# Will this change to a Trainium2 kernel pass its check?

The kernel runs 3 model parts in a row (fastc, vitl, phimoe) on the 8 cores of one Trainium2 chip. It is written with Tile and Bass and kept as a source tree under src/, which a build step joins into one file. The check builds it, runs it in the instruction-level simulator with the race detector on, and compares the outputs with a reference. The source before the change passes.

## The change

~~~diff
--- a/src/common/section.py
+++ b/src/common/section.py
@@ -62,10 +62,6 @@
         if self.ahead is not None:
             self._touches()
         order = in_order(self.tasks, self.name)
-        import os
-        if os.environ.get("SHOW") == self.name:
-            for x in order: print("T %7.2f %7.2f %-7s %5d %s" % (x.end - x.cost, x.end, x.engine, x.prio, getattr(x.emit, "__qualname__", "")[:70]))
-        if os.environ.get("SHOW"): print("SECTION", self.name, "%.1f" % max(t.end for t in order), {e: "%.1f" % sum(t.cost for t in order if t.engine == e) for e in ENGINES})
         order = order if self.warm is None else self._fill(order)
         sems, counts, done = self.env.semaphores.next(), dict.fromkeys(ENGINES, 0), {}
         for t in order:
--- a/src/phimoe/heads.py
+++ b/src/phimoe/heads.py
@@ -1,21 +1,21 @@
 from src.common.base import ALU, P
 from src.phimoe import config as c
 def project(env, cols, n, banks):
-    nc, h = env.nc, env.tile("ph_h")
-    wide = lambda name: cols(name).unsqueeze(2).to_broadcast([P, c.K, c.HALF])
-    twice = n.unsqueeze(1).to_broadcast([P, 2, c.KY, c.HALF])
-    nc.vector.tensor_tensor(h[:].rearrange("p (i k) b -> p i k b", i=2), twice, wide("g_a").rearrange("p (i k) b -> p i k b", i=2), ALU.mult)
-    nc.vector.tensor_tensor(h[:], h[:], wide("b_a"), ALU.add)
+    nc, h = env.nc, [env.arena.tile("ph_h", i) for i in range(2)]
+    for i in range(2):
+        wide = lambda name: cols(name)[:, c.KY * i : c.KY * i + c.KY].unsqueeze(2).to_broadcast([P, c.KY, c.HALF])
+        nc.vector.tensor_tensor(h[i][:], n, wide("g_a"), ALU.mult)
+        nc.vector.tensor_tensor(h[i][:], h[i][:], wide("b_a"), ALU.add)
     wq = [env.stream.take(f"phimoe_q{i}") for i in range(2)]
     wkv = env.stream.take("phimoe_kv")
     ps = env.bank(banks[0], [c.GROUP + 1, c.HALF])
     for g in range(c.GROUP + 1):
         for k in range(c.K):
             w = wq[k // 8][:, k % 8, g * P : g * P + P] if g < c.GROUP else wkv[:, 0, k, :]
-            nc.tensor.matmul(ps[:, g, :], w, h[:, k, :], start=k == 0, stop=k == c.K - 1)
+            nc.tensor.matmul(ps[:, g, :], w, h[k // c.KY][:, k % c.KY, :], start=k == 0, stop=k == c.K - 1)
     pv = env.bank(banks[1], [P])
     for k in range(c.K):
-        nc.tensor.matmul(pv[: c.HALF, :], h[:, k, :], wkv[:, 1, k, :], start=k == 0, stop=k == c.K - 1)
+        nc.tensor.matmul(pv[: c.HALF, :], h[k // c.KY][:, k % c.KY, :], wkv[:, 1, k, :], start=k == 0, stop=k == c.K - 1)
     sin, other, q, k, v = (env.tile(f"ph_{t}") for t in ("sin", "other", "q", "k", "v"))
     nc.vector.tensor_scalar_mul(other[:64], ps[64:], sin[64:])
     nc.vector.tensor_scalar_mul(other[64:], ps[:64], sin[:64])
--- a/src/phimoe/plan.py
+++ b/src/phimoe/plan.py
@@ -9,7 +9,7 @@
     "ph_n": ((1024,), BF16, "ptok", "ptok"),
     "ph_send": ((8, c.KY, c.HALF), BF16, "ptok", "ptok"),
     "ph_got": ((8, c.KY * c.HALF), BF16, "e4", "patt"),
-    "ph_h": ((c.K, c.HALF), BF16, "patt", "patt"),
+    "ph_h": ((2, c.KY, c.HALF), BF16, "patt", "patt"),
     "ph_sin": ((1,), F32, "att", "patt"),
     "ph_ones": ((1,), F32, "att", "patt"),
     "ph_v": ((c.HEAD,), BF16, "patt", "patt"),
~~~

## Review

The diff replaces one tile ph_h, obtained through env.tile, by two tiles obtained through env.arena.tile("ph_h", i), and reshapes its entry in src/phimoe/plan.py. Which lines of src/ name ph_h, arena.tile or a tile method, and where are these functions defined?

~~~text
$ grep -rnE 'ph_h\b|arena\.tile|def tile|class Arena|heads\.project|env\.arena|project\(' src
src/main.py:16:def tile_stack_fastc_vitl_phimoe_kernel(tc, ins, outs):
src/vitl/mlp.py:37:    hid = [env.arena.tile("mlp_hid", i) for i in range(8)]
src/vitl/attention.py:20:        parts, squared = heads.project_squared(sec, env, n, (4, 5, 6, 7), squares, -2.0)
src/vitl/attention.py:25:        made = [*heads.project(sec, env, n, (4, 5, 6, 7), -2.0), *rows_added]
src/vitl/attention.py:37:    values = heads.project_values(sec, env, n, (5, 7), 1.4, [bound.spread] if bounded else [])
src/vitl/heads.py:16:def project(sec, env, n, banks, prio):
src/schedule.py:126:            q, k, v = ph.project(env, cols["p_cols"], env.tile("ph_got")[:, 7, :].rearrange("p (k b) -> p k b", k=pc.KY), (1, 2))
src/common/section.py:23:        arena, (flying, late) = self.env.arena, self.ahead
src/common/section.py:24:        names = {id(t): n for n, t in arena.tiles.items()}
src/common/arena.py:24:class Arena:
src/common/arena.py:33:    def tile(self, name, part=None):
src/common/stream.py:23:        slot = env.arena.tile("ring", i) if i < SLOTS else env.arena.tile("late_ring", i - SLOTS)
src/common/env.py:20:        self.tile, self.bank = arena.tile, arena.bank
src/common/env.py:24:        self.zeros, self.spot = arena.tile("zeros"), arena.tile("spot")
src/common/env.py:27:        self.ident, self.ident32, self.minus_half, self.mean = (arena.tile(n) for n in ("ident", "ident32", "minus_half", "mean512"))
src/phimoe/plan.py:12:    "ph_h": ((c.K, c.HALF), BF16, "patt", "patt"),
src/phimoe/heads.py:3:def project(env, cols, n, banks):
src/phimoe/heads.py:4:    nc, h = env.nc, env.tile("ph_h")
src/fastc/first.py:14:    fh.project(sec, env, two, rot, env.tile("w_heads"), out, [*ready, *turned], ((0, 1, 2), (3, 4), (6, 0), (5,)))
src/fastc/heads.py:16:def project(sec, env, cols, rot, w, h, h_ready, banks):
~~~

The grep showed Arena.tile at src/common/arena.py:33, bound as env.tile at src/common/env.py:20, and mlp_hid at src/vitl/mlp.py:37 as another tile taken in parts. How does arena.tile place a tile, what does the part argument do to size, offset and lifetime, and is a tile cached on a later request?

~~~text
$ cat -n src/common/arena.py | sed -n '1,80p'
1	import concourse.bass as bass
2	from concourse import mybir
3	from src.common.base import F32, P
4	LIMIT, BANK = 204 * 1024, 2048
5	def size_of(shape, dtype):
6	    n = mybir.dt.size(dtype)
7	    for s in shape:
8	        n *= s
9	    return -(-n // 32) * 32
10	def pack(entries, stages):
11	    index = {s: i for i, s in enumerate(stages)}
12	    span = {name: (index[e[2]], index[e[3]], size_of(*e[:2])) for name, e in entries.items()}
13	    at = {}
14	    for name in sorted(span, key=lambda n: (-span[n][2], span[n][0], n)):
15	        first, last, size = span[name]
16	        taken = sorted((at[o], at[o] + span[o][2]) for o in at if span[o][0] <= last and first <= span[o][1])
17	        place = 0
18	        for lo, hi in taken:
19	            if lo - place >= size:
20	                break
21	            place = max(place, hi)
22	        at[name] = place
23	    return at, max(at[n] + span[n][2] for n in at)
24	class Arena:
25	    def __init__(self, tc, stack, stages, plans):
26	        self.entries = {name: entry for plan in plans for name, entry in plan.items()}
27	        assert len(self.entries) == sum(len(p) for p in plans), "a name is planned twice"
28	        self.tiles = {}
29	        self.at, self.top = pack(self.entries, stages)
30	        assert self.top <= LIMIT, f"the plan takes {self.top} bytes of {LIMIT}"
31	        self.sbuf = stack.enter_context(tc.tile_pool(name="arena", bufs=1))
32	        self.psum = stack.enter_context(tc.tile_pool(name="banks", bufs=1, space=bass.MemoryType.PSUM))
33	    def tile(self, name, part=None):
34	        shape, dtype = self.entries[name][:2]
35	        if part is not None:
36	            offset, label = self.at[name] + part * size_of(shape[1:], dtype), f"{name}{part}"
37	            return self.sbuf.tile([P, *shape[1:]], dtype, name=label, tag=label, offset=offset)
38	        if name not in self.tiles:
39	            self.tiles[name] = self.sbuf.tile([P, *shape], dtype, name=name, tag=name, offset=self.at[name])
40	        return self.tiles[name]
41	    def meet(self, a, b):
42	        (lo, hi), (low, high) = ((self.at[n], self.at[n] + size_of(*self.entries[n][:2])) for n in (a, b))
43	        return lo < high and low < hi
44	    def bank(self, first, shape, dtype=F32):
45	        return self.psum.tile([P, *shape], dtype, name=f"bank{first}", tag=f"bank{first}_{size_of(shape, dtype)}", offset=first * BANK)
~~~

The grep also showed the call of ph.project at src/schedule.py:126, which passes a slice of ph_got as n. In which section does this call stand, and which instructions surround it?

~~~text
$ cat -n src/schedule.py | sed -n '85,150p'
85	        n_all, n_mine = env.tile("n_all"), env.tile("n_mine")
86	        with exchange(env, ("repeat", [(n_all[:], n_mine[:], "R p f -> S p R f")])) as x:
87	            tail(env, cols, mix_all, env.tile("edge"), taps)
88	            landed = x.send()
89	            tail_end(env, cols["v_cols"])
90	            stream.ahead("vitl_up7")
91	            landed()
92	        marker = mark(env, n_all)
93	        stream.ahead("phimoe_kv", marker)
94	        base = env.tile("v_base")
95	        for i in range(2):
96	            part = slice(512 * i, 512 * i + 512)
97	            nc.gpsimd.tensor_tensor(base[:, part], env.tile("y0_b")[:], env.tile("vitl_b_o")[:, part], mybir.AluOpType.add)
98	        got, send = env.tile("vmix_all"), env.tile("vmix_send")
99	        y0 = nc.dram_tensor("y0_all", [fc.T, fc.D], send.dtype)
100	        with exchange(env, ("repeat", finish.moves(env, y0)), ("rearrange", [(got[:], send[:].rearrange("p (s t) -> p s t", s=8), "R p S f -> S p R f")])) as x:
101	            stored = x.send(0)
102	            def ahead(sec):
103	                pk.keys(sec, env, (4, 5), -20)
104	                return vh.prepare(sec, env, -20)
105	            va.attend(env, n_all, ahead)
106	            bound.redo(env, "v_at", lambda: va.attend(env, n_all))
107	            landed = x.send(1)
108	            stored()
109	            landed()
110	        marker = mark(env, got)
111	        token_moves = [(env.tile("ph_got")[:], env.tile("ph_send")[:].rearrange("p s k b -> p s (k b)"), "R p S f -> S p R f")]
112	        with exchange(env, ("rearrange", token_moves), ("repeat", vo.moves(env, 0)), ("repeat", vo.moves(env, 1))) as x:
113	            stream.ahead("phimoe_o0", marker)
114	            second_layer_rest(env, cols, got)
115	            store = lambda: nc.sync.dma_start(env.outs[0][:, :], y0[:, :], max_dma_last_dim=4096)
116	            on_first(env, store, marker, "the store would hold up the mix")
117	            first_stored = x.send(1)
118	            pt.tokens(env, [env.tile(f"y1_{lo // 512}")[:, lo % 512 : lo % 512 + hi - lo] for lo, hi in vitl.PIECES], (0, 1))
119	            landed = x.send(0)
120	            pt.keep_busy(env, 7, 12)
121	            first_stored()
122	            landed(hold=True)
123	            x.send(2)()
124	        on_first(env, lambda: vo.store(env, 0), mark(env, env.tile("ph_got")), "the store would hold up the tokens")
125	        with exchange(env, ("repeat", po.moves(env))) as x:
126	            q, k, v = ph.project(env, cols["p_cols"], env.tile("ph_got")[:, 7, :].rearrange("p (k b) -> p k b", k=pc.KY), (1, 2))
127	            w = pa.weights(env, q, k, env.tile("ph_keys"), (3, 4, 5))
128	            po.part(env, pa.mix(env, w, v, (6, 3)), 7)
129	            landed = x.send()
130	            po.residual(env, 5)
131	            pt.keep_busy(env, 7, 8)
132	            landed()
133	        on_first(env, lambda: vo.store(env, 1), mark(env, env.tile("ph_parts")), "the store would hold up the parts")
134	        po.finish(env, (0, 1, 2, 3, 4, 6))
~~~

The grep showed the plan entry of ph_h at src/phimoe/plan.py:12, with the lifetime patt to patt. Which tiles of the phimoe plan share that phase, and what shapes are declared there?

~~~text
$ cat -n src/phimoe/plan.py | sed -n '1,60p'
1	from src.common.base import BF16, F32
2	from src.phimoe import config as c
3	ROWS = c.HALF * c.GROUP
4	PLAN = {
5	    "ph_keys": ((c.HALF, c.CACHE), BF16, "e3", "patt"),
6	    "own_mask": ((c.HALF,), F32, "start", "patt"),
7	    "y1_all0": ((8, 512), BF16, "e4", "pout"),
8	    "y1_all1": ((8, 512), BF16, "e4", "pout"),
9	    "ph_n": ((1024,), BF16, "ptok", "ptok"),
10	    "ph_send": ((8, c.KY, c.HALF), BF16, "ptok", "ptok"),
11	    "ph_got": ((8, c.KY * c.HALF), BF16, "e4", "patt"),
12	    "ph_h": ((c.K, c.HALF), BF16, "patt", "patt"),
13	    "ph_sin": ((1,), F32, "att", "patt"),
14	    "ph_ones": ((1,), F32, "att", "patt"),
15	    "ph_v": ((c.HEAD,), BF16, "patt", "patt"),
16	    "ph_other": ((c.GROUP + 1, c.HALF), F32, "patt", "patt"),
17	    "ph_q": ((c.HALF, c.GROUP), BF16, "patt", "patt"),
18	    "ph_k": ((c.HALF,), BF16, "patt", "patt"),
19	    "ph_cols": ((2, ROWS), F32, "patt", "patt"),
20	    "ph_prod": ((c.HALF, c.GROUP), F32, "patt", "patt"),
21	    "ph_low": ((2,), F32, "patt", "patt"),
22	    "ph_p": ((c.CACHE + 1,), BF16, "patt", "patt"),
23	    "ph_own": ((c.HALF,), BF16, "patt", "patt"),
24	    "ph_inv": ((ROWS,), F32, "patt", "patt"),
25	    "ph_w": ((3, ROWS), BF16, "patt", "patt"),
26	    "ph_mix": ((c.HALF, c.GROUP), BF16, "patt", "patt"),
27	    "ph_part": ((c.D // 128 * c.HALF,), BF16, "patt", "pout"),
28	    "ph_parts": ((8, c.D // 128 * c.HALF), BF16, "patt", "pout"),
29	    "ph_x": ((1024,), BF16, "patt", "pout"),
30	    "ph_xcols": ((2, c.KY, c.HALF), BF16, "patt", "pout"),
31	    "ph_y": ((c.D // 128, 2, c.HALF), BF16, "pout", "pout"),
32	    "y2": ((c.D,), BF16, "pout", "pout"),
33	}
~~~

The entries show pack placing by whole size and lifetime, and Arena.tile with a part placing at an offset from the entry, uncached and absent from arena.tiles; the call stands inside the exchange at src/schedule.py:125. The hazards are shared bytes of the two parts, a lost wait on ph_got or ph_h, and index bounds. What do all uses of h in project, including its rear half, look like?

~~~text
$ cat -n src/phimoe/heads.py | sed -n '1,60p'
1	from src.common.base import ALU, P
2	from src.phimoe import config as c
3	def project(env, cols, n, banks):
4	    nc, h = env.nc, env.tile("ph_h")
5	    wide = lambda name: cols(name).unsqueeze(2).to_broadcast([P, c.K, c.HALF])
6	    twice = n.unsqueeze(1).to_broadcast([P, 2, c.KY, c.HALF])
7	    nc.vector.tensor_tensor(h[:].rearrange("p (i k) b -> p i k b", i=2), twice, wide("g_a").rearrange("p (i k) b -> p i k b", i=2), ALU.mult)
8	    nc.vector.tensor_tensor(h[:], h[:], wide("b_a"), ALU.add)
9	    wq = [env.stream.take(f"phimoe_q{i}") for i in range(2)]
10	    wkv = env.stream.take("phimoe_kv")
11	    ps = env.bank(banks[0], [c.GROUP + 1, c.HALF])
12	    for g in range(c.GROUP + 1):
13	        for k in range(c.K):
14	            w = wq[k // 8][:, k % 8, g * P : g * P + P] if g < c.GROUP else wkv[:, 0, k, :]
15	            nc.tensor.matmul(ps[:, g, :], w, h[:, k, :], start=k == 0, stop=k == c.K - 1)
16	    pv = env.bank(banks[1], [P])
17	    for k in range(c.K):
18	        nc.tensor.matmul(pv[: c.HALF, :], h[:, k, :], wkv[:, 1, k, :], start=k == 0, stop=k == c.K - 1)
19	    sin, other, q, k, v = (env.tile(f"ph_{t}") for t in ("sin", "other", "q", "k", "v"))
20	    nc.vector.tensor_scalar_mul(other[:64], ps[64:], sin[64:])
21	    nc.vector.tensor_scalar_mul(other[64:], ps[:64], sin[:64])
22	    for out, part in ((q[:].rearrange("p b g -> p g b"), slice(0, c.GROUP)), (k[:].unsqueeze(1), slice(c.GROUP, c.GROUP + 1))):
23	        nc.vector.scalar_tensor_tensor(out, ps[:, part, :], cols("cos"), other[:, part, :], ALU.mult, ALU.add)
24	    nc.scalar.copy(v[: c.HALF], pv[: c.HALF, :])
25	    return q, k, v
~~~

The plan lines gave the ph_h shape through c.K, c.KY and c.HALF, without values, and the diff slices cols("g_a") and cols("b_a"). What are these constants, and who else uses the tiles registry of the arena?

~~~text
$ grep -rnE '^(K|KY|HALF|GROUP|D|HEAD|CACHE|K, |KY, |HALF, )|[^A-Z]KY[^A-Z].*= |p_cols|g_a|b_a\b|\.tiles\b|SHOW|def cols' src
src/vitl/config.py:4:K, KY = 8, 4
src/vitl/config.py:21:    return [(n, plain(ins["vitl_" + n])) for n in ("g_a", "b_a", "b_q", "b_k", "b_v", "g_m", "b_m", "b_up")]
src/vitl/fold.py:7:        first = lambda k=k: nc.vector.tensor_scalar_mul(top[:, 0, :], w[:, k, :], cols("g_a", k))
src/vitl/fold.py:9:        then = lambda k=k: nc.vector.scalar_tensor_tensor(out[:, k, :], w[:, k + c.KY, :], cols("g_a", k + c.KY), top[:, 0, :], ALU.mult, ALU.add)
src/vitl/fold.py:14:    rounded = sec.add("vector", 0.1, lambda: nc.vector.tensor_copy(b[:], cols("b_a")), [], [b, cols.tile])
src/schedule.py:43:    for name in ("f_three", "v_cols", "p_cols"):
src/schedule.py:71:            for i, name in enumerate(("f_three", "v_cols", "p_cols")):
src/schedule.py:126:            q, k, v = ph.project(env, cols["p_cols"], env.tile("ph_got")[:, 7, :].rearrange("p (k b) -> p k b", k=pc.KY), (1, 2))
src/common/section.py:24:        names = {id(t): n for n, t in arena.tiles.items()}
src/common/section.py:66:        if os.environ.get("SHOW") == self.name:
src/common/section.py:68:        if os.environ.get("SHOW"): print("SECTION", self.name, "%.1f" % max(t.end for t in order), {e: "%.1f" % sum(t.cost for t in order if t.engine == e) for e in ENGINES})
src/common/base.py:6:GROUPS = [list(range(CORES))]
src/common/arena.py:28:        self.tiles = {}
src/common/arena.py:38:        if name not in self.tiles:
src/common/arena.py:39:            self.tiles[name] = self.sbuf.tile([P, *shape], dtype, name=name, tag=name, offset=self.at[name])
src/common/arena.py:40:        return self.tiles[name]
src/common/stream.py:6:        self.env, self.loads, self.order, self.tiles, self.slots = env, dict(loads), [k for k, _ in loads], {}, {}
src/common/stream.py:13:        while key not in self.tiles:
src/common/stream.py:14:            name = self.order[len(self.tiles)]
src/common/stream.py:32:        self.tiles[key], self.slots[key] = view, slot
src/common/stream.py:34:        return self.tiles[key]
src/common/attention.py:17:        self.sec, self.env, self.tiles, self.scale = sec, env, tiles, scale
src/common/attention.py:66:        for step, r in enumerate(range(0, self.tiles, group)):
src/common/attention.py:85:                        flags = {"start": ends == (0, 0), "stop": ends == (self.tiles - 1, n - 1)}
src/common/attention.py:92:            self.clock = base + cost * self.tiles / group
src/phimoe/config.py:4:HALF, K, KY = 16, 16, 8
src/phimoe/config.py:22:    return [("cos", pair("phimoe_cos")), ("sin", pair("phimoe_sin"))] + [(n, plain(ins["phimoe_" + n])) for n in ("g_a", "b_a")]
src/phimoe/heads.py:7:    nc.vector.tensor_tensor(h[:].rearrange("p (i k) b -> p i k b", i=2), twice, wide("g_a").rearrange("p (i k) b -> p i k b", i=2), ALU.mult)
src/phimoe/heads.py:8:    nc.vector.tensor_tensor(h[:], h[:], wide("b_a"), ALU.add)
src/program.py:7:    return [("f_zero", zero, "start"), ("f_one", one, "f1"), ("f_two", two, "tail"), ("f_three", three, "tail"), ("v_cols", vc.vectors(ins), "vout"), ("p_cols", pc.vectors(ins), "patt")]
src/fastc/first.py:11:    write = scaled(sec, env, out, n, two("g_a"), two("b_a"), [two.tile])
src/fastc/config.py:4:K = D // 128
src/fastc/config.py:37:    groups.append([(n, plain(v(n))) for n in ("g_a", "b_a", "b_o", "g_c", "b_c")])
src/fastc/tail.py:14:    pk.prepare(sec, env, cols["p_cols"])
~~~

Arena.tile passes an explicit offset and a tag to the tile method of a pool at src/common/arena.py:37 and 39. Where in the library is that offset handled?

~~~text
$ grep -rnE 'offset: int|offset=None|overlap|def tile\(|class TilePool|def release' lib/concourse
(library or docs, not printed)
~~~

With KY 8, K 16, HALF 16 and BF16, the parts take 256 bytes each, together the 512 of the old entry, so pack sees the same size. All matmul indices k // 8, k % 8 stay inside. The library grep pointed to tile_rust.pyi:111-174, which was not read. The diff also deletes a local import os in section.py: does any remaining line of that file need it?

~~~text
$ cat -n src/common/section.py | sed -n '1,80p'
1	from src.common.tasks import DRAIN, ENGINES, Task, in_order
2	ZEROS = 0.22
3	class Section:
4	    def __init__(self, env, name, warm=None):
5	        self.env, self.name, self.tasks, self.banks, self.users, self.ahead = env, name, [], {}, {}, None
6	        self.warm = None if warm is None else self.bank(warm)
7	    def bank(self, first, width=512):
8	        if first not in self.banks:
9	            self.banks[first] = self.env.bank(first, [width])
10	        return self.banks[first]
11	    def _zeros(self, bank=None):
12	        zeros, out = self.env.zeros, self.warm if bank is None else bank
13	        return self.env.nc.tensor.matmul(out[:, :512], zeros[:, :128], zeros[:], start=True, stop=True)
14	    def idle(self, count, bank, width=512):
15	        for _ in range(count):
16	            self.zeros_task(self.bank(bank, width), -9)
17	    def preload(self, func):
18	        spot = self.env.spot
19	        self.add("scalar", 1.3, lambda: self.env.nc.scalar.activation(spot[:1], spot[:1], func), [], [spot], -9)
20	    def touch(self, flying=(), late=()):
21	        self.ahead = (flying, late)
22	    def _touches(self):
23	        arena, (flying, late) = self.env.arena, self.ahead
24	        names = {id(t): n for n, t in arena.tiles.items()}
25	        for engine in ("scalar", "vector"):
26	            used = {id(t): t for task in self.tasks if task.engine == engine for t in task.uses}
27	            named = [t for i, t in used.items() if i in names and names[i] not in late and not any(arena.meet(names[i], f) for f in flying)]
28	            tiles = [t for t in named if not names[id(t)].startswith("spot")]
29	            tiles += [t for t in self.banks.values() if id(t) in used]
30	            run, spot, source = getattr(self.env.nc, engine), self.env.tile(f"spot_{engine}"), self.env.minus_half
31	            def wait(run=run, spot=spot, tiles=tiles, engine=engine):
32	                run.clobber_nop([run.lower_ap(t[:]) for t in tiles])
33	                return run.memset(spot[:1], 0.0) if engine == "vector" else run.copy(spot[:1], source[:1])
34	            self.add(engine, 1.0, wait, [], [*tiles, spot, *([] if engine == "vector" else [source])], -8)
35	    def zeros_task(self, bank, prio, at=0.0):
36	        self.add("tensor", ZEROS, lambda: self._zeros(bank), [], [self.env.zeros], prio, fills=bank, at=at)
37	    def _fill(self, order):
38	        out, end = [], None
39	        for t in order:
40	            if t.engine == "tensor":
41	                start = t.end - t.cost
42	                gap = start - end if end is not None else 0.0
43	                gap -= DRAIN
44	                if gap > 0.5:
45	                    for _ in range(min(int((gap - 0.25) / 0.24), int(1.9 * gap + 1), 16)):
46	                        out.append(Task("tensor", ZEROS, self._zeros, (), [self.warm, self.env.zeros], 0))
47	                end = t.end
48	            out.append(t)
49	        return out
50	    def add(self, engine, cost, emit, after=(), uses=(), prio=None, fills=None, drains=None, at=0.0):
51	        drains = [] if drains is None else drains if isinstance(drains, list) else [drains]
52	        banks = [*drains, *([] if fills is None else [fills])]
53	        if fills is not None:
54	            users = self.users.setdefault(id(fills), [])
55	            after, users[:] = [*after, *users], []
56	        task = Task(engine, cost, emit, after, [*uses, *banks], len(self.tasks) if prio is None else prio, at)
57	        for bank in banks:
58	            self.users.setdefault(id(bank), []).append(task)
59	        self.tasks.append(task)
60	        return task
61	    def run(self):
62	        if self.ahead is not None:
63	            self._touches()
64	        order = in_order(self.tasks, self.name)
65	        import os
66	        if os.environ.get("SHOW") == self.name:
67	            for x in order: print("T %7.2f %7.2f %-7s %5d %s" % (x.end - x.cost, x.end, x.engine, x.prio, getattr(x.emit, "__qualname__", "")[:70]))
68	        if os.environ.get("SHOW"): print("SECTION", self.name, "%.1f" % max(t.end for t in order), {e: "%.1f" % sum(t.cost for t in order if t.engine == e) for e in ENGINES})
69	        order = order if self.warm is None else self._fill(order)
70	        sems, counts, done = self.env.semaphores.next(), dict.fromkeys(ENGINES, 0), {}
71	        for t in order:
72	            counts[t.engine] += 1
73	            t.count = counts[t.engine]
74	            for tile in t.uses:
75	                done.setdefault(id(tile), (tile, {}))[1][t.engine] = t.count
76	        keys = {(sems[e], n): [] for e, n in counts.items() if n}
77	        for tile, last in done.values():
78	            for e, n in last.items():
79	                keys.setdefault((sems[e], n), []).append(tile)
80	        engine = lambda e: getattr(self.env.nc, e)
~~~

The last grep did not show what the p_cols reader returns, though src/schedule.py:43 and 71 fetch it and callers use .tile and calls on it. Where is the class of this reader, with its call method?

~~~text
$ grep -rnE '__call__|class Cols|class Col|class |self\.tile\b|\.tile\(\[|_h[01]\b|return .*cols|Scheduler|schedul|TileContext|import os|os\.environ' src
src/main.py:2:from src import program, schedule
src/main.py:20:        arena = Arena(tc, stack, schedule.STAGES, plans)
src/main.py:23:        schedule.run(env)
src/schedule.py:61:    with env.tc.manual_schedule(engines=ORDERED):
src/common/section.py:3:class Section:
src/common/section.py:65:        import os
src/common/section.py:66:        if os.environ.get("SHOW") == self.name:
src/common/section.py:68:        if os.environ.get("SHOW"): print("SECTION", self.name, "%.1f" % max(t.end for t in order), {e: "%.1f" % sum(t.cost for t in order if t.engine == e) for e in ENGINES})
src/common/arena.py:24:class Arena:
src/common/arena.py:37:            return self.sbuf.tile([P, *shape[1:]], dtype, name=label, tag=label, offset=offset)
src/common/arena.py:39:            self.tiles[name] = self.sbuf.tile([P, *shape], dtype, name=name, tag=name, offset=self.at[name])
src/common/arena.py:45:        return self.psum.tile([P, *shape], dtype, name=f"bank{first}", tag=f"bank{first}_{size_of(shape, dtype)}", offset=first * BANK)
src/common/semaphores.py:2:class Semaphores:
src/common/stream.py:4:class Stream:
src/common/bound.py:17:class Bound:
src/common/bound.py:21:        self.shift = self.tile = shift = env.tile(f"{name}_shift")
src/common/columns.py:8:class Columns:
src/common/columns.py:11:        self.raw, self.tile = env.tile(f"{name}_raw"), env.tile(name)
src/common/columns.py:28:        return sec.add("vector", 0.25, lambda: nc.vector.tensor_copy(self.tile[:], out), [made], [self.tile], 900, drains=ps)
src/common/columns.py:33:        nc.vector.tensor_copy(self.tile[:], ps[:, :rows])
src/common/columns.py:34:    def __call__(self, key, k=None):
src/common/columns.py:36:        return self.tile[:, start : start + n] if k is None else self.tile[:, start + k : start + k + 1]
src/common/env.py:17:class Env:
src/common/env.py:20:        self.tile, self.bank = arena.tile, arena.bank
src/common/attention.py:9:class Head:
src/common/attention.py:11:        self.q, self.k, self.v, self.row, self.tile, self.span, self.pieces, self.after, self.index = q, k, v, row, tile, span, pieces, list(after), index
src/common/attention.py:15:class Attention:
src/common/exchange.py:3:class Exchange:
src/common/tasks.py:3:class Task:
src/build.py:43:class Module:
src/build.py:112:            self.edit(n.lineno, line.index(n.name.encode(), line.index(b"class " if isinstance(n, ast.ClassDef) else b"def ", n.col_offset) + 4), n.name, self.prefix + n.name)
src/program.py:7:    return [("f_zero", zero, "start"), ("f_one", one, "f1"), ("f_two", two, "tail"), ("f_three", three, "tail"), ("v_cols", vc.vectors(ins), "vout"), ("p_cols", pc.vectors(ins), "patt")]
src/fastc/conv.py:53:        return sec.add("scalar", 0.36, silu, [first], [n_tile, out, cols.tile])
~~~

A split h lets the first k // 8 half of the matmuls become ready sooner than the second half, and wq at src/phimoe/heads.py:14 splits likewise; a further hazard is interleaved PSUM accumulation groups. Which pages tell whether Tile may reorder instructions of one engine, and how overlapping tiles at explicit offsets wait?

~~~text
$ grep -rnE 'reorder|program order|explicit offset|offset=|overlapping tile|same bytes|releases? (the|its)|accumulation group|has_written|priority' docs
(library or docs, not printed)
~~~

The Columns call at src/common/columns.py:34-36 returns a two-dimensional view of the tile, and the whole-src grep showed the import os and os.environ lines only in the deleted block. The last grep pointed to docs/trainium-docs/programming-models/02-tile.md:48-65. What exactly does a first write of a tile at an explicit offset wait for?

~~~text
$ cat -n docs/trainium-docs/programming-models/02-tile.md | sed -n '25,95p'
(library or docs, not printed)
~~~

The grep also showed env.tc.manual_schedule(engines=ORDERED) at src/schedule.py:61, which bears on whether the matmuls of src/phimoe/heads.py:12-18 can interleave. Which engines does ORDERED hold, and which stages stand in STAGES, the list that decides the lifetime of ph_h?

~~~text
$ cat -n src/schedule.py | sed -n '18,84p'
18	from src.phimoe import heads as ph
19	from src.phimoe import keys as pk
20	from src.phimoe import output as po
21	from src.phimoe import tokens as pt
22	from src.program import vectors
23	from src.vitl import attention as va
24	from src.vitl import config as vitl
25	from src.vitl import heads as vh
26	from src.vitl import output as vo
27	from src.vitl.rest import second_layer_rest
28	STAGES = ("start", "f1", "e1", "att", "e2", "tail", "e3", "vatt", "e4", "vout", "ptok", "patt", "pout")
29	ORDERED = {mybir.EngineType.PE, mybir.EngineType.Activation, mybir.EngineType.DVE, mybir.EngineType.Pool}
30	def begin(env, cols):
31	    nc, sync = env.nc, env.nc.sync
32	    cols["f_zero"].load(nc.gpsimd)
33	    env.load_identity(nc.gpsimd)
34	    env.stream.ahead("fastc_f1up0")
35	    rows, pid = inputs.load_tokens(env, sync, nc.scalar)
36	    env.pid = pid
37	    nc.scalar.activation(env.spot[:1], env.spot[:1], ACT.Silu)
38	    env.stream.ahead("fastc_f1down1")
39	    raw = inputs.load_tables(env, sync, pid)
40	    cols["f_two"].load(sync)
41	    env.stream.ahead("fastc_v")
42	    cols["f_one"].load(nc.gpsimd)
43	    for name in ("f_three", "v_cols", "p_cols"):
44	        cols[name].load(sync)
45	    for name in ("vitl_b_o", "vitl_b_down"):
46	        spread(env, name, sync)
47	    pa.load_mask(env, sync)
48	    bound.load(env, sync)
49	    zeros, bank = env.zeros, env.bank(7, [512])
50	    def warm(count):
51	        for _ in range(count):
52	            nc.tensor.matmul(bank[:], zeros[:, :128], zeros[:], start=True, stop=True)
53	    h, base = start.first_norm(env, cols["f_zero"], cols["f_one"], rows, (1, 2), warm)
54	    fh.constants(env)
55	    gather.load_ones(env, nc.gpsimd)
56	    nc.gpsimd.memset(env.tile("rot")[:], 0.0)
57	    return h, base, raw, gather.prepare(env)
58	def run(env):
59	    nc, stream = env.nc, env.stream
60	    cols = {name: Columns(env, name, specs) for name, specs, _ in vectors(env.ins)}
61	    with env.tc.manual_schedule(engines=ORDERED):
62	        h, base, raw, (q, k, values) = begin(env, cols)
63	        moves = gather.moves(env, q, k, values)
64	        with exchange(env, ("rearrange", moves)) as x:
65	            first_half(env, cols, h, base, raw)
66	            x.send()()
67	        marker = mark(env, q)
68	        stream.ahead("fastc_f2down1", marker)
69	        mix_send, mix_all, taps = env.tile("mix_send"), env.tile("mix_all"), env.tile("taps")
70	        with exchange(env, ("rearrange", [(mix_all[: fc.HEAD], mix_send[: fc.HEAD], "R p S f -> S p R f")])) as x:
71	            for i, name in enumerate(("f_three", "v_cols", "p_cols")):
72	                cols[name].turn(i)
73	            def background(sec):
74	                two, three, sums = cols["f_two"], cols["f_three"], []
75	                center_biases(sec, env, (two, three), 7, 800, 8.0)
76	                center(sec, env, "fastc_o", 810, 10.0, sums)
77	                center(sec, env, "fastc_pw2", 820, 11.5, sums)
78	                _, bias = fold(sec, env, two, three, "pw1", ["fastc_pw1"], 7, 850, 15.0)
79	                conv.halved_bias(sec, env, bias)
80	            fa.attend(env, q, k, values, cols["f_two"], background)
81	            bound.redo(env, "f_at", lambda: fa.attend(env, q, k, values, cols["f_two"]))
82	            x.send()()
83	        marker = mark(env, mix_all)
84	        stream.ahead("vitl_up1", marker)
~~~

The Tile page says that the first write at an explicit offset waits for the last uses of tiles written earlier on those bytes. STAGES holds patt as twelfth stage, and ORDERED holds PE, Activation, DVE and Pool, so the lines show these in the manual set; how Tile honours it was not read. The waits on stream, exchange and keep_busy stay unread. Does the changed kernel pass the check?

## Verdict

1. The change splits ph_h into two tiles of KY columns, splits each of the two vector operations that write h in two, and deletes debug prints. The grep for import os and os.environ showed src/common/section.py:65-68 alone, so nothing printed needs the import.
2. Memory: each part takes 8*16*2 = 256 bytes, placed at 0 and 256 of the entry by src/common/arena.py:36. The entry stays 512 bytes. The parts do not overlap. ph_got (e4 to patt) shares stage patt with ph_h, so pack separates the source from both.
3. Waits: before, one tile at an explicit offset waited for earlier users of its bytes. Now each part does, by 02-tile.md:48. Each part is requested once, before its first write.
4. Values: n is [P, 8, 16] from src/schedule.py:126. Part i takes columns 8i to 8i+7, a plain slice of the view at src/common/columns.py:36. Matmuls read part k // 8, column k % 8, the same elements in the same order, with the same BF16 rounding.
5. Heaviest risk: matmuls of the first half ready early could interleave accumulation groups in one bank. src/schedule.py:61 names PE in manual_schedule, so PE likely keeps source order and stalls at k = 8. The scheduler code was not read, so this is open but weighs little.
6. The exchange and stream code was not read; the diff leaves their calls unchanged. This also stays open, and a pass is likely.

Forecast: passes.

## The check

~~~text
tile_stack_fastc_vitl_phimoe.py: 49 modules, 1940 lines
Relative error of output 0 in the simulator: 4.699e-03
Relative error of output 1 in the simulator: 5.434e-03
Relative error of output 2 in the simulator: 6.196e-03
1 passed
~~~

## What the pass rests on

The changed kernel passed, with relative errors between 4.699e-03 and 6.196e-03 in the three outputs. The passing result did not show which order PE kept. The byte placement of the two parts, 0 and 256 from the entry, is the buffer choice under test. Does the kernel fail when the second part is placed on the bytes of the first?

The second part has 256 bytes of its own, set by part * size_of(shape[1:], dtype) at src/common/arena.py:36. Placed on the first part's bytes, its first write on the vector engine must wait for the last read of the first part, which is a matmul of the pv loop. That matmul stands on PE behind the matmuls of g = 0, of which the one with k = 8 already reads the second part. The vector write and that matmul should then wait on each other, and the build's scheduler likely reports a deadlock.

~~~diff
--- a/src/phimoe/heads.py
+++ b/src/phimoe/heads.py
@@ -1,7 +1,7 @@
 from src.common.base import ALU, P
 from src.phimoe import config as c
 def project(env, cols, n, banks):
-    nc, h = env.nc, [env.arena.tile("ph_h", i) for i in range(2)]
+    nc, h = env.nc, [env.arena.tile("ph_h", 0) for i in range(2)]
     for i in range(2):
         wide = lambda name: cols(name)[:, c.KY * i : c.KY * i + c.KY].unsqueeze(2).to_broadcast([P, c.KY, c.HALF])
         nc.vector.tensor_tensor(h[i][:], n, wide("g_a"), ALU.mult)
~~~

A deadlock at the build is likely: Tile's scheduler should find the second part waiting for the release of the first part's slot, while a matmul that reads the second part stands ahead of the first part's last reader on PE.

~~~text
tile_stack_fastc_vitl_phimoe.py: 49 modules, 1940 lines
E   concourse.bass_interp.DeadlockException: Deadlock detected!
E   Tile ph_h0_4622 (needed by I-4625, InstTensorTensor from src/phimoe/heads.py:7) is waiting for a slot of tag 'ph_h0' (without tag= or offset=, a tile's tag is its name) of pool 'arena' (bufs=1); all of that tag's slots are held by ph_h0_4621.
E   If the tiles on a line above must be live at the same time, raise bufs= for their tag or give some of them another tag.
E   If tiles on the same bytes must be live at the same time, give one of them other bytes, for example with offset= or a larger ring window.
Core 0 deadlocked waiting for tile slot ph_h0_4622 (space=SB, bytes=32768, tag=Some("ph_h0_arena_95")) in I-4625
(cores stuck: [0]; every core's waits and its program are in check.log)
1 failed
~~~

## Why

In src/phimoe/heads.py, project fills two halves of ph_h, and src/common/arena.py:36 gives each half its own label and 256 bytes inside the 512-byte entry. The matmuls of g = 0 read both halves, and the later pv loop reads both again, so both are live together. With part 0 requested twice, the build stopped in Tile's scheduler: the second tile, needed by the multiply at line 7, waited for the slot of tag ph_h0, held by the first. That try merged tag and bytes at once, so it does not isolate either. What held here was storage for all K columns of h through the pv loop, in one tile or in two; what failed was one half-size slot serving both halves.

Read before the verdict: src/common/arena.py:1-80, src/schedule.py:85-150, src/phimoe/plan.py:1-60, src/phimoe/heads.py:1-60, src/common/section.py:1-80, docs/trainium-docs/programming-models/02-tile.md:25-95, src/schedule.py:18-84.
